# Will this change to a Trainium2 kernel pass its check?

The kernel runs 3 model parts in a row (w2v, aftf, olmo1) on the 8 cores of one Trainium2 chip. It is written with Tile and Bass and kept as a source tree under src/, which a build step joins into one file. The check builds it, runs it in the instruction-level simulator with the race detector on, and compares the outputs with a reference. The source before the change passes.

## The change

~~~diff
--- a/src/aftf/plan.py
+++ b/src/aftf/plan.py
@@ -24,8 +24,8 @@
     **{f"h2_s{h}": (124 * KB + 512 + 512 * h, (128, 8, 32), BF16, 12, 14) for h in range(2)},
     **{f"h2_d{h}": ((127 + 4 * h) * KB, (128, 8, 256), BF16, 10, 14) for h in range(2)},
     **{f"hid2_{h}": ((155 + 2 * h) * KB, (128, 4, 256), BF16, 14, 14) for h in range(2)},
-    **{f"p2_{h}_s{j}": ((165 + 4 * h + 2 * j) * KB, (128, 8, 128), BF16, 14, 15) for h in range(2) for j in range(2)},
-    **{f"p2_{h}_d{j}": ((173 + 4 * h + 2 * j) * KB, (128, 8, 128), BF16, 10, 15) for h in range(2) for j in range(2)},
+    **{f"p2_{h}_s{j}": ((165 + 8 * h + 2 * j) * KB, (128, 8, 128), BF16, 14, 15) for h in range(2) for j in range(2)},
+    **{f"p2_{h}_d{j}": ((169 + 8 * h + 2 * j) * KB, (128, 8, 128), BF16, 10, 15) for h in range(2) for j in range(2)},
     "y2": (42 * KB, (64, 1024), BF16, 15, 17),
     "bo2": (199 * KB, (64, 1024), BF16, 5, 8),
     "bd2": (201 * KB, (64, 1024), BF16, 5, 15),
--- /dev/null
+++ b/src/common/warm.py
@@ -0,0 +1,9 @@
+from src.common.section import section
+def run(K, n):
+    with section(K, "warm") as s:
+        ident = K.A["ident"]
+        for _ in range(n):
+            step = K.nc.tensor.matmul(K.A.bank(7)[:, 0:128], lhsT=ident[:, :], rhs=ident[:, :], start=True, stop=True)
+        s.pe.tick(step)
+        s.last(s.pe, ident, K.A.pair[3])
+
--- a/src/olmo1/plan.py
+++ b/src/olmo1/plan.py
@@ -1,18 +1,18 @@
 from src.common.types import BF16, F32
 KB = 1024
 GATE_AT = (0, 46, 86, 26)
-DOWN_AT = (70, 78, 181, 143)
+DOWN_AT = (70, 78, 181, 165)
 PLAN = {
-    **{f"gate{i}": (GATE_AT[i] * KB, (128, 2, 8, 256), BF16, (2, 2, 12, 15)[i], 16) for i in range(4)},
-    **{f"upw{i}": (GATE_AT[i] * KB + 8 * KB, (128, 2, 8, 256), BF16, (2, 2, 12, 15)[i], 16) for i in range(4)},
-    **{f"dn{i}": (DOWN_AT[i] * KB, (128, 8, 2, 256), BF16, (13, 13, 14, 14)[i], 17) for i in range(4)},
+    **{f"gate{i}": (GATE_AT[i] * KB, (128, 2, 8, 256), BF16, (2, 2, 12, 15)[i], (15, 16, 16, 16)[i]) for i in range(4)},
+    **{f"upw{i}": (GATE_AT[i] * KB + 8 * KB, (128, 2, 8, 256), BF16, (2, 2, 12, 15)[i], (15, 16, 16, 16)[i]) for i in range(4)},
+    **{f"dn{i}": (DOWN_AT[i] * KB, (128, 8, 2, 256), BF16, (13, 13, 14, 16)[i], 17) for i in range(4)},
     "z3_s": (67 * KB, (128, 16, 32), BF16, 15, 16),
     "z3_d": (135 * KB, (128, 8, 512), BF16, 11, 16),
     "sel": (44 * KB, (32, 224), BF16, 14, 17),
     "sel_f": (45 * KB, (32, 224), F32, 14, 14),
     "res3": (20 * KB, (32, 8, 256), BF16, 16, 17),
     **{f"hid3_s{q}": ((62 + q) * KB, (128, 2, 256), BF16, 16, 17) for q in range(4)},
-    **{f"hid3_d{q}": ((102 + 8 * q) * KB, (128, 8, 512), BF16, 16, 17) for q in range(4)},
+    **{f"hid3_d{q}": ((127, 156, 0, 8)[q] * KB, (128, 8, 512), BF16, 16, 17) for q in range(4)},
     "sg0": (193 * KB, (128, 256), F32, 16, 16),
     "sg1": (194 * KB, (128, 256), F32, 16, 16),
     **{f"y3_{i}": (66 * KB + 512 * i, (128, 256), BF16, 17, 17) for i in range(2)},
--- a/src/schedule.py
+++ b/src/schedule.py
@@ -2,7 +2,7 @@
 from src.aftf import groups as aftf_groups
 from src.aftf import load as aftf_load
 from src.aftf import plan as aftf_plan
-from src.common import arena, consts, exchange, finish, mlp, project, stores
+from src.common import arena, consts, exchange, finish, mlp, project, stores, warm
 from src.common.context import Kernel
 from src.olmo1 import down, gateup
 from src.olmo1 import enter as olmo1_enter
@@ -53,10 +53,12 @@
         gather(K, "hA_d", "hA_s")
         attend.steps(K, both, 4)
         mlp.run(K, A, range(4), loads=olmo1_load.gate_up(K, 0) + olmo1_load.gate_up(K, 1))
-        mlp.run(K, A, downs=range(4), beside=both)
+        mlp.run(K, A, downs=range(4))
         scatter(K, "pA_d0", "pA_s0")
-        mlp.run(K, A, downs=range(4, 8), beside=both)
-        scatter(K, "pA_d1", "pA_s1")
+        mlp.run(K, A, downs=range(4, 8))
+        pA = scatter(K, "pA_d1", "pA_s1", later=True)
+        attend.steps(K, both, 5)
+        pA()
         scatter(K, "mixB_d", "mixB_s")
         aftf_load.cast(K)
         olmo1_load.cast(K)
@@ -70,9 +72,9 @@
         project.columns(K, B)
         x1()
         gather(K, "hB_d", "hB_s")
+        warm.run(K, 40)
         mix.run(K, aftf_load.late(K))
         scatter(K, "mix2_d", "mix2_s")
-        stores.send_stripes(K, a["y0_root"], w2v.A.stripes, a["yA"])
         mlp.run(K, B, range(3))
         project.matmuls(K, P)
         project.norm(K, P)
@@ -80,8 +82,9 @@
         for p in (C, D):
             project.columns(K, p)
             gather(K, p.hd, p.h)
+        stores.send_stripes(K, a["y0_root"], w2v.A.stripes, a["yA"])
         mlp.run(K, B, downs=(0, 1, 2, 3))
-    with exchange.round_of(K, 7, "p2_0_d0", "p2_0_d1", "p2_1_d0", "p2_1_d1", "pB_d0", "pB_d1", "z3_d"):
+    with exchange.round_of(K, 3, "p2_0_d0", "p2_0_d1", "z3_d"):
         mlp.run(K, C, range(4), range(4), loads=olmo1_load.down(K, 0) + olmo1_load.down(K, 1))
         scatter(K, "p2_0_d0", "p2_0_s0")
         mlp.run(K, C, downs=range(4, 8))
@@ -95,20 +98,23 @@
         mlp.run(K, B, downs=(6, 7))
         mlp.run(K, D, downs=range(8))
         z3()
-        for name in ("pB_{}0", "pB_{}1", "p2_1_{}0", "p2_1_{}1"):
-            scatter(K, name.format("d"), name.format("s"))
+    with exchange.round_of(K, 7, "hid3_d0", "hid3_d1", "pB_d0", "pB_d1", "p2_1_d0", "p2_1_d1", "res3"):
         gateup.quarter(K, 0, olmo1_load.gate_up(K, 2) + olmo1_load.gate_up(K, 3))
-        gateup.quarter(K, 1)
+        gather(K, "hid3_d0", "hid3_s0")
+        scatter(K, "pB_d0", "pB_s0")
+        scatter(K, "pB_d1", "pB_s1")
+        gateup.quarter(K, 1, olmo1_load.down(K, 2) + olmo1_load.down(K, 3))
+        gather(K, "hid3_d1", "hid3_s1")
+        scatter(K, "p2_1_d0", "p2_1_s0")
+        scatter(K, "p2_1_d1", "p2_1_s1")
+        scatter(K, "res3", "y2c")
+        down.selector(K)
+    with exchange.round_of(K, 6, "hid3_d2", "hid3_d3", "y0_root", "y1_root", "y2_root0", "y2_root1"):
+        for q in (2, 3):
+            gateup.quarter(K, q)
+            gather(K, f"hid3_d{q}", f"hid3_s{q}")
         finish.run(K, B)
         finish.run(K, D)
-    with exchange.round_of(K, 9, "y0_root", "y1_root", "res3", "hid3_d0", "hid3_d1", "hid3_d2", "hid3_d3", "y2_root0", "y2_root1"):
-        scatter(K, "res3", "y2c")
-        down.selector(K)
-        load_(K, "olmo1_4", olmo1_load.down(K, 2) + olmo1_load.down(K, 3))
-        for q in range(4):
-            if q > 1:
-                gateup.quarter(K, q)
-            gather(K, f"hid3_d{q}", f"hid3_s{q}")
         stores.send_stripes(K, a["y0_root"], w2v.B.stripes, a["yB"])
         stores.send_stripes(K, a["y1_root"], ((0, 1), (256, 1)), a["y2"])
         stores.store(K, 0, a["y0_root"])
@@ -120,6 +126,6 @@
         stores.store(K, 2, a[f"y2_root{i}"], 128 * i)
 def gather(K, dst, src, later=False):
     return exchange.gather(K, K.A[dst][:, :, :], K.A[src][:, :, :], later)
-def scatter(K, dst, src):
-    exchange.scatter(K, K.A[dst][:, :, :], K.A[src][:, :, :])
+def scatter(K, dst, src, later=False):
+    return exchange.scatter(K, K.A[dst][:, :, :], K.A[src][:, :, :], later)
 
--- a/src/w2v/attend.py
+++ b/src/w2v/attend.py
@@ -98,4 +98,5 @@
         attend.into(s, (4, 6))
         for _ in range(n):
             attend.step()
+    assert len(attend.copied) == len(attend.flipped) or attend.flipped[-1][1] == 4, "only bank 4 is kept during a pause"
 
~~~

## Review

The change moves tile offsets in two plan files, splits exchange rounds and adds a warm section. Question: what is the full order of sections and rounds in src/schedule.py before the change?

~~~text
$ cat -n src/schedule.py | sed -n '1,80p'
1	from src.aftf import enter, mix, near
2	from src.aftf import groups as aftf_groups
3	from src.aftf import load as aftf_load
4	from src.aftf import plan as aftf_plan
5	from src.common import arena, consts, exchange, finish, mlp, project, stores
6	from src.common.context import Kernel
7	from src.olmo1 import down, gateup
8	from src.olmo1 import enter as olmo1_enter
9	from src.olmo1 import load as olmo1_load
10	from src.olmo1 import plan as olmo1_plan
11	from src.w2v import attend, load, qkv
12	from src.w2v import enter as w2v_enter
13	from src.w2v import config as w2v
14	from src.w2v import plan as w2v_plan
15	from src.w2v.groups import GROUP
16	PLAN = {**consts.PLAN, **w2v_plan.PLAN, **aftf_plan.PLAN, **olmo1_plan.PLAN}
17	def run(tc, ins, outs):
18	    nc = tc.nc
19	    with nc.sbuf_tensor("arena", [128, arena.SIZE // 4], arena.F32) as slab:
20	        K = Kernel(tc, ins, outs, arena.Arena(nc, slab, PLAN))
21	        with tc.manual_schedule():
22	            stages(K)
23	def stages(K):
24	    a, load_ = K.A, K.stream.issue
25	    A, B, (C, D), P = GROUP["A"], GROUP["B"], aftf_groups.STRIPES, aftf_groups.PROJECT
26	    load_(K, "first", load.first(K))
27	    K.read_rank()
28	    load.norm_vectors(K)
29	    consts.make(K)
30	    load_(K, "heads", load.entered(K) + load.heads(K) + aftf_load.positions(K) + load.kept(K))
31	    load.other_vectors(K)
32	    with exchange.round_of(K, 6, "h0_1", "mixA_d", "mixB_d", "hA_d", "pA_d0", "pA_d1"):
33	        load.cast(K, 0, 16)
34	        w2v_enter.run(K)
35	        gather(K, "h0_1", "h0_s")
36	        load.biases(K)
37	        load.cast(K, 16, 39)
38	        near.weigh(K)
39	        qkv.run(K, 0)
40	        near.flip(K)
41	        load.residual(K)
42	        qkv.run(K, 1, load.second(K) + aftf_load.early(K))
43	        aftf_load.vectors(K)
44	        olmo1_load.vectors(K)
45	        aftf_load.biases(K)
46	        both = attend.Attend(K, (w2v.A, w2v.B))
47	        attend.steps(K, both, 12)
48	        scatter(K, "mixA_d", "mixA_s")
49	        attend.steps(K, both, 4)
50	        project.matmuls(K, A)
51	        project.norm(K, A)
52	        project.columns(K, A)
53	        gather(K, "hA_d", "hA_s")
54	        attend.steps(K, both, 4)
55	        mlp.run(K, A, range(4), loads=olmo1_load.gate_up(K, 0) + olmo1_load.gate_up(K, 1))
56	        mlp.run(K, A, downs=range(4), beside=both)
57	        scatter(K, "pA_d0", "pA_s0")
58	        mlp.run(K, A, downs=range(4, 8), beside=both)
59	        scatter(K, "pA_d1", "pA_s1")
60	        scatter(K, "mixB_d", "mixB_s")
61	        aftf_load.cast(K)
62	        olmo1_load.cast(K)
63	    with exchange.round_of(K, 6, "x1_d", "hB_d", "mix2_d", "h2_d0", "h2_d1", "y0_root"):
64	        finish.run(K, A, ("stg2", 0))
65	        enter.run(K, a["yA"])
66	        project.matmuls(K, B)
67	        project.columns(K, aftf_groups.ENTER)
68	        x1 = gather(K, "x1_d", "x1_s", later=True)
69	        project.norm(K, B)
70	        project.columns(K, B)
71	        x1()
72	        gather(K, "hB_d", "hB_s")
73	        mix.run(K, aftf_load.late(K))
74	        scatter(K, "mix2_d", "mix2_s")
75	        stores.send_stripes(K, a["y0_root"], w2v.A.stripes, a["yA"])
76	        mlp.run(K, B, range(3))
77	        project.matmuls(K, P)
78	        project.norm(K, P)
79	        mlp.run(K, B, (3,))
80	        for p in (C, D):
~~~

The change moves tile offsets in two plan files and splits exchange rounds. Question: what do the remaining lines of src/schedule.py order after the round that the change renumbers?

~~~text
$ cat -n src/schedule.py | sed -n '80,130p'
80	        for p in (C, D):
81	            project.columns(K, p)
82	            gather(K, p.hd, p.h)
83	        mlp.run(K, B, downs=(0, 1, 2, 3))
84	    with exchange.round_of(K, 7, "p2_0_d0", "p2_0_d1", "p2_1_d0", "p2_1_d1", "pB_d0", "pB_d1", "z3_d"):
85	        mlp.run(K, C, range(4), range(4), loads=olmo1_load.down(K, 0) + olmo1_load.down(K, 1))
86	        scatter(K, "p2_0_d0", "p2_0_s0")
87	        mlp.run(K, C, downs=range(4, 8))
88	        scatter(K, "p2_0_d1", "p2_0_s1")
89	        mlp.run(K, D, range(4))
90	        finish.run(K, C, ("stg2", 2))
91	        olmo1_enter.run(K, a["y2"])
92	        mlp.run(K, B, downs=(4, 5))
93	        olmo1_enter.columns(K)
94	        z3 = gather(K, "z3_d", "z3_s", later=True)
95	        mlp.run(K, B, downs=(6, 7))
96	        mlp.run(K, D, downs=range(8))
97	        z3()
98	        for name in ("pB_{}0", "pB_{}1", "p2_1_{}0", "p2_1_{}1"):
99	            scatter(K, name.format("d"), name.format("s"))
100	        gateup.quarter(K, 0, olmo1_load.gate_up(K, 2) + olmo1_load.gate_up(K, 3))
101	        gateup.quarter(K, 1)
102	        finish.run(K, B)
103	        finish.run(K, D)
104	    with exchange.round_of(K, 9, "y0_root", "y1_root", "res3", "hid3_d0", "hid3_d1", "hid3_d2", "hid3_d3", "y2_root0", "y2_root1"):
105	        scatter(K, "res3", "y2c")
106	        down.selector(K)
107	        load_(K, "olmo1_4", olmo1_load.down(K, 2) + olmo1_load.down(K, 3))
108	        for q in range(4):
109	            if q > 1:
110	                gateup.quarter(K, q)
111	            gather(K, f"hid3_d{q}", f"hid3_s{q}")
112	        stores.send_stripes(K, a["y0_root"], w2v.B.stripes, a["yB"])
113	        stores.send_stripes(K, a["y1_root"], ((0, 1), (256, 1)), a["y2"])
114	        stores.store(K, 0, a["y0_root"])
115	        stores.store(K, 1, a["y1_root"])
116	        for i in range(2):
117	            down.run(K, i)
118	            stores.send_columns(K, a[f"y2_root{i}"], a[f"y3_{i}"])
119	    for i in range(2):
120	        stores.store(K, 2, a[f"y2_root{i}"], 128 * i)
121	def gather(K, dst, src, later=False):
122	    return exchange.gather(K, K.A[dst][:, :, :], K.A[src][:, :, :], later)
123	def scatter(K, dst, src):
124	    exchange.scatter(K, K.A[dst][:, :, :], K.A[src][:, :, :])
~~~

The prints showed the order of both schedule halves. Question: how does src/common/exchange.py order a round's landing tiles, semaphores and senders?

~~~text
$ cat -n src/common/exchange.py | sed -n '1,40p'
1	from contextlib import contextmanager
2	from concourse import mybir
3	from concourse.replica_groups import get_cc_xor_peer_info
4	from src.common.section import whole
5	from src.common.types import CORES, GROUPS
6	@contextmanager
7	def round_of(K, transfers, *filled):
8	    outs = [whole(K.A[n]) for n in filled]
9	    with K.tc.collective(replica_groups=GROUPS, shared_outs=outs, sems=transfers) as cc:
10	        K.round = (cc, iter(cc.sems))
11	        yield
12	        assert next(K.round[1], None) is None, "the round has transfers left"
13	def send(K, dst, src, later, **how):
14	    cc, sems = K.round
15	    arrived = next(sems)
16	    with K.nc.named_scope("send_" + src.tensor.name):
17	        inc = cc.remote_dma_broadcast_einops(dst, src, remote_sem=arrived, **how)
18	        if later:
19	            return lambda: cc.wait_inc(arrived, inc, acquire=[dst], block_collective=True)
20	        cc.wait_inc(arrived, inc, acquire=[dst])
21	def gather(K, dst, src, later=False):
22	    flat = src if len(src.shape) == 2 else src.rearrange("p k t -> p (k t)")
23	    return send(K, dst, flat, later, repeat="R p c -> S p R c")
24	def scatter(K, dst, src, later=False):
25	    return send(K, dst, src, later, rearrange="R p S c -> S p R c")
26	def to_root(K, dst, parts):
27	    cc, sems = K.round
28	    arrived = next(sems)
29	    for place, src in parts(0):
30	        K.nc.gpsimd.dma_start(out=place, in_=src)
31	    for arm in K.tc.SwitchCoreId([mybir.EngineType.Pool], n=128):
32	        rank = arm.logical % CORES
33	        if rank:
34	            peer = get_cc_xor_peer_info(arm.logical, rank)
35	            for place, src in parts(rank):
36	                cc.remote_dma(place, src, remote_sem=arrived, pid=peer.peer_pid, routing_id=peer.peer_routing_id, dma_engine_mask=peer.peer_dma_mask)
37	        else:
38	            masks = [get_cc_xor_peer_info(arm.logical + r, r).peer_dma_mask for r in range(1, CORES)]
39	            cc.wait_entry_barrier(synchronizes=[whole(dst)])
40	            cc.wait_inc(arrived, len(parts(0)) * sum(m.bit_count() for m in masks), acquire=[whole(dst)])
~~~

The prints showed the order of both schedule halves. Question: how does src/common/arena.py place tiles and check that they share no bytes?

~~~text
$ cat -n src/common/arena.py | sed -n '1,28p'
1	from src.common.types import BF16, F32
2	SIZE = 207 * 1024
3	PAIRS = 4
4	def width(shape, dtype):
5	    n = 4 if dtype == F32 else 2
6	    for d in shape[1:]:
7	        n *= d
8	    return n
9	def check(plan):
10	    rows = [(o, o + width(s, t), a, b, n) for n, (o, s, t, a, b) in plan.items()]
11	    for i, (lo, hi, a, b, n) in enumerate(rows):
12	        assert hi <= SIZE and lo % 32 == 0, f"{n} ends at {hi}"
13	        for lo2, hi2, a2, b2, n2 in rows[:i]:
14	            assert hi <= lo2 or hi2 <= lo or b < a2 or b2 < a, f"{n} and {n2} share bytes in stages {max(a, a2)}..{min(b, b2)}"
15	class Arena:
16	    def __init__(self, nc, slab, plan):
17	        check(plan)
18	        base = nc.lookup_mloc(slab).addr
19	        self.t = {n: nc.alloc_sbuf_tensor_at(n, list(s), t, offset=base + o) for n, (o, s, t, _, _) in plan.items()}
20	        for name, shape in (("y0_root", [1280, 1024]), ("y1_root", [512, 1024]), ("y2_root0", [128, 2048]), ("y2_root1", [128, 2048])):
21	            self.t[name] = nc.dram_tensor(name, shape, BF16)
22	        self.pair = [nc.alloc_psum_tensor(f"pair{i}", [128, 2, 512], F32) for i in range(PAIRS)]
23	    def __getitem__(self, name):
24	        return self.t[name]
25	    def bank(self, i):
26	        return self.pair[i // 2][:, i % 2, :]
27	    def half(self, i):
28	        return self.pair[i // 2][:, i % 2, :].bitcast(BF16)
~~~

The change adds an assertion over copied and flipped at the end of src/w2v/attend.py. Question: when does that assertion hold after the pauses at 12, 4, 4 and 5 steps?

~~~text
$ cat -n src/w2v/attend.py | sed -n '1,80p'
1	from src.common.section import section
2	from src.common.types import ACTF, ALU, AX
3	from src.w2v.config import BLOCK
4	def units(g, b):
5	    q0, n = g.spans[b]
6	    return [(g, b, e, q0 + 128 * i, 128 * i) for i in range(n // 128) for e in range(2)] + [(g, b, None, q0 + n - 64, n - 64)]
7	def pieces(g, b):
8	    q, end = g.spans[b][0], sum(g.spans[b])
9	    while q < end:
10	        stop = min(end, (q // 256 + 1) * 256)
11	        yield q - g.spans[b][0], q // 256, q % 256 // 32, (stop - q) // 32
12	        q = stop
13	class Attend:
14	    def __init__(self, K, groups):
15	        self.K, self.s, self.i = K, None, 0
16	        self.todo = [u for g in groups for b in range(2) for u in units(g, b)]
17	        self.exps, self.scaled, self.flipped, self.copied, self.mixed = [], [], [], [], []
18	    def into(self, s, flips):
19	        assert len(self.flipped) == len(self.copied) or self.flipped[-1][1] in flips, "transposes wait in a bank that is given up"
20	        self.s, self.flips = s, flips
21	    def ends(self, i):
22	        return 0 <= i < len(self.todo) and (i + 1 == len(self.todo) or self.todo[i + 1][:2] != self.todo[i][:2])
23	    def step(self):
24	        K, s, i, n = self.K, self.s, self.i, len(self.todo)
25	        if 0 <= i - 4 < n:
26	            self.copied.append(copy(K, s, self.todo[i - 4], i - 4, *self.flipped[i - 4]))
27	        if i < n:
28	            self.exps.append(weigh(K, s, self.todo[i], i, self.exps[-2:-1], [m for m, _ in self.flipped[i - 4 : i - 3]]))
29	        if 0 <= i - 3 < n:
30	            n_free = len(self.flips) - 1
31	            bank = self.flips[(i - 3) % len(self.flips)]
32	            self.flipped.append(flip(K, s, i - 3, bank, self.scaled[i - 3], self.copied[-1 - n_free : -n_free or None]))
33	        if 0 <= i - 1 < n:
34	            self.scaled.append(scale(K, s, i - 1, self.exps[i - 1]))
35	        if self.ends(i - 4):
36	            self.mixed.append(mix(K, s, *self.todo[i - 4][:2], self.copied[-2:], self.mixed[-1:]))
37	        self.i += 1
38	def weigh(K, s, unit, i, pair_free, p_free):
39	    nc, a = K.nc, K.A
40	    g, b, e, q0, _ = unit
41	    q, kT, pair, p, att = a["q" + g.name], a["kT"], a.pair[i % 2], a[f"p{i % 4}"], a["att1"]
42	    st = att[:, i, :]
43	    s.pe.wait(*pair_free)
44	    for half in range(2):
45	        c = BLOCK * b + 320 * half
46	        for e1 in (0, 1) if e is None else (e,):
47	            rows = slice(64 * e1, 64 * e1 + 64)
48	            out, cols = (pair[rows, half, 0:320], slice(q0, q0 + 64)) if e is None else (pair[:, half, 0:320], slice(q0, q0 + 128))
49	            step = nc.tensor.matmul(out, lhsT=q[rows, cols], rhs=kT[rows, c : c + 320], start=True, stop=True)
50	    s.dve.wait(s.pe.tick(step))
51	    top = s.dve.tick(nc.vector.tensor_reduce(out=st[:, 0:1], in_=pair[:, :, 0:320], axis=AX.XY, op=ALU.max, negate=True))
52	    s.act.wait(top, *p_free)
53	    out = p[:, :].rearrange("p (h c) -> p h c", h=2)
54	    s.last(s.pe, q, kT)
55	    s.last(s.act, pair, att, p)
56	    return s.act.tick(nc.scalar.activation(out=out, in_=pair[:, :, 0:320], func=ACTF.Exp, bias=st[:, 0:1], scale=1.0, accum_out=st[:, 1:2]))
57	def scale(K, s, i, ready):
58	    nc, p, att = K.nc, K.A[f"p{i % 4}"], K.A["att1"]
59	    st = att[:, i, :]
60	    s.dve.wait(ready)
61	    s.dve.wait(s.dve.tick(nc.vector.reciprocal(st[:, 2:3], st[:, 1:2])))
62	    s.last(s.dve, p, att)
63	    return s.dve.tick(nc.vector.tensor_scalar(out=p[:, :], in0=p[:, :], scalar1=st[:, 2:3], scalar2=None, op0=ALU.mult))
64	def flip(K, s, i, bank, ready, bank_free):
65	    nc, p, ps = K.nc, K.A[f"p{i % 4}"], K.A.half(bank)
66	    s.pe.wait(ready, *bank_free)
67	    for r in range(5):
68	        step = nc.tensor.transpose(ps[:, 128 * r : 128 * r + 128], p[:, 128 * r : 128 * r + 128], K.A["ident"][:, :])
69	    s.last(s.pe, p, K.A["ident"], K.A.pair[bank // 2])
70	    return s.pe.tick(step), bank
71	def copy(K, s, unit, i, ready, bank):
72	    nc, a = K.nc, K.A
73	    _, b, e, _, c = unit
74	    cols = a.half(bank)[:, 0:640].rearrange("p (r t) -> p r t", r=5)
75	    clock, put = (s.dve, nc.vector.tensor_copy) if i % 4 == 3 else (s.act, nc.scalar.copy)
76	    clock.wait(ready)
77	    for e1 in (0, 1) if e is None else (e,):
78	        pT, n = a[f"pT{2 * b + e1}"], 64 if e is None else 128
79	        step = put(pT[:, :, c : c + n], cols[:, :, 64 * e1 : 64 * e1 + 64] if e is None else cols)
80	        s.last(clock, pT, a.pair[bank // 2])
~~~

The new hid3_d and dn3 offsets may overlap tiles of the w2v plan. Question: which offsets, shapes and phases does src/w2v/plan.py give its tiles?

~~~text
$ cat -n src/w2v/plan.py | sed -n '1,53p'
1	from src.common.types import BF16, F32
2	KB = 1024
3	PLAN = {
4	    **{f"xt{t}": ((46 + 2 * t) * KB, (128, 1024), BF16, 0, 0) for t in range(5)},
5	    "xe1": (56 * KB, (80, 1024), BF16, 0, 0),
6	    "h0_s": (58 * KB, (128, 8, 80), BF16, 0, 1),
7	    "h0_0": (0, (128, 8, 640), BF16, 0, 1),
8	    "h0_1": (10 * KB, (128, 8, 640), BF16, 0, 1),
9	    "wq1": (121 * KB, (128, 8, 128), BF16, 0, 1),
10	    "wk1": (123 * KB, (128, 8, 128), BF16, 0, 1),
11	    "wv1": (125 * KB, (128, 8, 128), BF16, 0, 1),
12	    "vT": (190 * KB, (128, 640), BF16, 1, 1),
13	    "qA": (135 * KB, (128, 512), BF16, 1, 6),
14	    "qB": (136 * KB, (128, 768), BF16, 1, 6),
15	    "kT": (137 * KB + 512, (128, 1280), BF16, 1, 6),
16	    "v": (140 * KB, (128, 10, 128), BF16, 1, 6),
17	    "p0": (142 * KB + 512, (128, 640), BF16, 2, 6),
18	    "p1": (142 * KB + 1792, (128, 640), BF16, 2, 6),
19	    "p2": (142 * KB + 3072, (128, 640), BF16, 2, 6),
20	    "p3": (142 * KB + 4352, (128, 640), BF16, 2, 6),
21	    **{f"pT{i}": ((181 * KB, 147 * KB + 512)[i // 2] + 4480 * (i % 2), (128, 5, 448), BF16, 2, 6) for i in range(4)},
22	    "wo1": (70 * KB, (128, 8, 1024), BF16, 0, 7),
23	    "wup1": (86 * KB, (128, 8, 512), BF16, 0, 9),
24	    "wdn1": (94 * KB, (128, 4, 1024), BF16, 0, 11),
25	    "xA": (102 * KB, (64, 1024), F32, 0, 8),
26	    "xB": (106 * KB, (96, 1024), F32, 0, 13),
27	    "xAb": (110 * KB, (64, 1024), BF16, 0, 1),
28	    "xBb": (112 * KB, (96, 1024), BF16, 0, 1),
29	    "mixA_s": (114 * KB, (128, 8, 64), BF16, 2, 4),
30	    "mixA_d": (115 * KB, (128, 8, 64), BF16, 0, 4),
31	    "mixB_s": (116 * KB, (128, 8, 96), BF16, 3, 7),
32	    "mixB_d": (117 * KB + 512, (128, 8, 96), BF16, 0, 7),
33	    "hA_s": (121 * KB, (128, 8, 64), BF16, 4, 6),
34	    "hB_s": (122 * KB, (128, 8, 96), BF16, 7, 9),
35	    "hA_d": (127 * KB, (128, 8, 512), BF16, 0, 6),
36	    "hB_d": (143 * KB, (128, 8, 768), BF16, 7, 9),
37	    "hidA": (159 * KB, (128, 4, 512), BF16, 6, 6),
38	    "hidB": (159 * KB, (128, 4, 768), BF16, 9, 11),
39	    **{f"pA_s{h}": (165 * KB + 4096 * h, (128, 8, 256), BF16, 6, 8) for h in range(2)},
40	    **{f"pA_d{h}": (173 * KB + 4096 * h, (128, 8, 256), BF16, 0, 8) for h in range(2)},
41	    **{f"pB_s{h}": (181 * KB + 6144 * h, (128, 8, 384), BF16, 11, 13) for h in range(2)},
42	    **{f"pB_d{h}": (143 * KB + 6144 * h, (128, 8, 384), BF16, 11, 13) for h in range(2)},
43	    "yA": (193 * KB, (64, 1024), BF16, 8, 10),
44	    "yB": (195 * KB, (96, 1024), BF16, 13, 14),
45	    "vec1_b": (199 * KB, (128, 40), BF16, 0, 1),
46	    "vec1": (197 * KB, (128, 40), F32, 0, 13),
47	    "bo1": (66 * KB, (96, 1024), BF16, 0, 1),
48	    "bd1": (68 * KB, (96, 1024), BF16, 0, 13),
49	    "st1": (62 * KB + 512, (128, 6, 16), F32, 0, 1),
50	    "stg1": (197 * KB + 768, (128, 2, 16), F32, 4, 13),
51	    "att1": (63 * KB, (128, 20, 4), F32, 2, 6),
52	    "zg": (64 * KB, (96, 1024), BF16, 4, 7),
53	}
~~~

The mlp calls lose their beside argument in the change. Question: how does src/common/mlp.py use beside, loads and banks?

~~~text
$ cat -n src/common/mlp.py | sed -n '1,58p'
1	from src.common.section import section
2	from src.common.types import ACTF
3	def chunks(T):
4	    n = 8 if 8 * T <= 512 else 4
5	    return [(r, n) for r in range(0, 8, n)]
6	class Banks:
7	    def __init__(self, K, s):
8	        self.K, self.s, self.i, self.emptied = K, s, 0, []
9	    def take(self, n):
10	        self.s.pe.wait(*self.emptied[-2:-1] if self.i > 1 else ())
11	        self.i += 1
12	        return self.K.A.bank(6 + (self.i - 1) % 2)[:, 0:n]
13	    def give(self, mark):
14	        self.emptied.append(mark)
15	        return mark
16	def up(K, s, p, banks, tiles):
17	    nc, a, T = K.nc, K.A, p.T
18	    h, w, hid = a[p.hd], a[p.wup], a[p.hid]
19	    for j in tiles:
20	        for r0, nr in chunks(T):
21	            ps = banks.take(nr * T)
22	            for k in range(8):
23	                cols = h[:, r0 : r0 + nr, T * k : T * k + T]
24	                mm = nc.tensor.matmul(ps, lhsT=w[:, k, 128 * j : 128 * j + 128], rhs=cols, start=k == 0, stop=k == 7)
25	            s.act.wait(s.pe.tick(mm))
26	            b, out = a[p.vec][:, p.bup + j : p.bup + j + 1], hid[:, j, r0 * T : r0 * T + nr * T]
27	            s.last(s.pe, h, w)
28	            s.last(s.act, hid, a[p.vec], a.pair[3])
29	            banks.give(s.act.tick(nc.scalar.activation(out=out, in_=ps, func=ACTF.Gelu_apprx_tanh, bias=b)))
30	            yield
31	def down(K, s, p, banks, tiles):
32	    nc, a, T = K.nc, K.A, p.T
33	    w, hid = a[p.wdn], a[p.hid]
34	    s.pe.wait(*banks.emptied[-1:])
35	    for j in tiles:
36	        for r0, nr in chunks(T):
37	            ps = banks.take(nr * T)
38	            for k in range(4):
39	                mm = nc.tensor.matmul(ps, lhsT=w[:, k, 128 * j : 128 * j + 128], rhs=hid[:, k, r0 * T : r0 * T + nr * T], start=k == 0, stop=k == 3)
40	            e, copy = ((s.dve, nc.vector.tensor_copy), (s.act, nc.scalar.copy))[banks.i % 2]
41	            e.wait(s.pe.tick(mm))
42	            out = a[f"{p.ps}{j // 4}"]
43	            s.last(s.pe, w, hid)
44	            s.last(e, out, a.pair[3])
45	            banks.give(e.tick(copy(out[:, r0 : r0 + nr, T * (j % 4) : T * (j % 4) + T], ps.rearrange("p (s t) -> p s t", t=T))))
46	            yield
47	def run(K, p, ups=(), downs=(), beside=None, loads=()):
48	    a = K.A
49	    with section(K, f"mlp_{p.hid}_{len(ups)}{len(downs)}") as s:
50	        banks = Banks(K, s)
51	        if beside:
52	            beside.into(s, (4,))
53	        for other, steps in ((None, up(K, s, p, banks, ups)), (beside, down(K, s, p, banks, downs))):
54	            for _ in steps:
55	                if banks.i == 1:
56	                    K.stream.put(K, s, loads, (s.pe, 1))
57	                if other:
58	                    other.step()
~~~

src/w2v/attend.py lines 19 to 37 show the bank logic; mlp lines 12, 34 and 45 use banks 6 and 7, while beside takes bank 4. Hazards named: dn2 at 181 KB over pB_s0 and pB_s1, dn3 over p2_0 tiles, hid3_d2 and hid3_d3 over gate0 and upw0, hid3_d0 over h2_d. Question: what does gateup.quarter read, and where does it put loads?

~~~text
$ cat -n src/olmo1/gateup.py | sed -n '1,24p'
1	from src.common.section import section
2	from src.common.types import ACTF, ALU
3	def quarter(K, q, loads=()):
4	    nc, a = K.nc, K.A
5	    z, hid = a["z3_d"], a[f"hid3_s{q}"]
6	    names = (f"gate{q}", f"upw{q}")
7	    with section(K, f"gateup{q}") as s:
8	        for j in range(2):
9	            ps, sg = a.pair[(2 * q + j) % 4], a[f"sg{j}"]
10	            for i, w in enumerate(names):
11	                for c in range(16):
12	                    lhsT = a[w][:, c // 8, c % 8, 128 * j : 128 * j + 128]
13	                    step = nc.tensor.matmul(ps[:, i, 0:256], lhsT=lhsT, rhs=z[:, :, 32 * c : 32 * c + 32], start=c == 0, stop=c == 15)
14	                full = s.pe.tick(step)
15	                if s.pe.n == 1:
16	                    K.stream.put(K, s, loads, full)
17	                if i == 0:
18	                    s.act.wait(full)
19	                    ready = s.act.tick(nc.scalar.activation(out=sg[:, :], in_=ps[:, 0, 0:256], func=ACTF.Silu))
20	            s.dve.wait(full, ready)
21	            done = s.dve.tick(nc.vector.tensor_tensor(out=hid[:, j, :], in0=sg[:, :], in1=ps[:, 1, 0:256], op=ALU.mult))
22	            s.free(done, a.pair[(2 * q + j) % 4], sg)
23	        s.last(s.pe, z, *(a[w] for w in names))
24	        s.last(s.dve, hid)
~~~

The change delays arrivals and adds more rounds. Question: what do the docs say about collective rounds, the entry barrier and block_collective?

~~~text
$ grep -rnE 'block_collective|shared_outs|entry.barrier|wait_inc' docs
(library or docs, not printed)
~~~

The docs grep points to docs/trainium-docs/programming-models/02-tile.md 87, 120 and 328. Question: per 02-tile.md after line 140, what is guaranteed for accesses before and after a section?

~~~text
$ cat -n docs/trainium-docs/programming-models/02-tile.md | sed -n '138,200p'
(library or docs, not printed)
~~~

Lines 13 to 37 of attend.py give 20 units and 24 needed steps if att1 at (128, 20, 4) bounds them. Question: which bank and tiles does mix in attend.py use, and how does steps open its section?

~~~text
$ cat -n src/w2v/attend.py | sed -n '80,100p'
80	        s.last(clock, pT, a.pair[bank // 2])
81	    return clock.tick(step)
82	def mix(K, s, g, b, ready, bank_free):
83	    nc, a, n = K.nc, K.A, g.spans[b][1]
84	    out, mixed = a.bank(5)[:, 0:n], a[f"mix{g.name}_s"]
85	    s.pe.wait(*ready, *bank_free)
86	    for r in range(5):
87	        for e in range(2):
88	            rows, pT = slice(64 * e, 64 * e + 64), a[f"pT{2 * b + e}"]
89	            step = nc.tensor.matmul(out[rows, :], lhsT=a["v"][:, 5 * b + r, rows], rhs=pT[:, r, 0:n], start=r == 0, stop=r == 4)
90	            s.last(s.pe, pT, a["v"])
91	    s.dve.wait(s.pe.tick(step))
92	    for c, h, s0, ns in pieces(g, b):
93	        step = nc.vector.tensor_copy(mixed[:, s0 : s0 + ns, 32 * h : 32 * h + 32], out[:, c : c + 32 * ns].rearrange("p (s i) -> p s i", i=32))
94	    s.last(s.dve, mixed, a.pair[2])
95	    return s.dve.tick(step)
96	def steps(K, attend, n):
97	    with section(K, f"attend{attend.i}") as s:
98	        attend.into(s, (4, 6))
99	        for _ in range(n):
100	            attend.step()
~~~

The unit count follows from spans. attend.py line 98 gives steps banks 4 and 6. Question: which spans, T, pd and at values do the group and config files set?

~~~text
$ grep -rnE 'span|Group\(|sems|stripes|BLOCK =|pd|SimpleNamespace' src
src/schedule.py:75:        stores.send_stripes(K, a["y0_root"], w2v.A.stripes, a["yA"])
src/schedule.py:112:        stores.send_stripes(K, a["y0_root"], w2v.B.stripes, a["yB"])
src/schedule.py:113:        stores.send_stripes(K, a["y1_root"], ((0, 1), (256, 1)), a["y2"])
src/common/section.py:18:    def __init__(self, nc, sems, done):
src/common/section.py:21:        self.clocks = [Clock(self, getattr(nc, e), sem) for e, sem in zip(ENGINES, sems)]
src/common/section.py:38:        s = Section(K.nc, K.sems, done)
src/common/finish.py:9:            pd = a[f"{p.pd}{half}"]
src/common/finish.py:12:                    mm = nc.tensor.matmul(ps[rows, 128 * j : 128 * j + 128], lhsT=pd[:, r, T * j : T * j + T], rhs=a["ident"][:, :], start=r == 0, stop=r == 7)
src/common/finish.py:19:            s.last(s.pe, pd, a["ident"])
src/common/exchange.py:9:    with K.tc.collective(replica_groups=GROUPS, shared_outs=outs, sems=transfers) as cc:
src/common/exchange.py:10:        K.round = (cc, iter(cc.sems))
src/common/exchange.py:14:    cc, sems = K.round
src/common/exchange.py:15:    arrived = next(sems)
src/common/exchange.py:27:    cc, sems = K.round
src/common/exchange.py:28:    arrived = next(sems)
src/common/context.py:11:    sems: list = field(default_factory=list)
src/common/context.py:17:        self.sems = [self.tc.alloc_semaphore("steps_" + e) for e in ENGINES]
src/common/stores.py:3:def send_stripes(K, dst, stripes, src):
src/common/stores.py:5:        return [(rows(dst, first, step, 32 * rank, 32), src[32 * h : 32 * h + 32, :]) for h, (first, step) in enumerate(stripes)]
src/aftf/groups.py:1:from types import SimpleNamespace
src/aftf/groups.py:3:ENTER = SimpleNamespace(T=MINE, at=0, z="zg2", h="x1_s", vec="vec2", gain=GA, bias=BA, banks=(4, 5))
src/aftf/groups.py:4:PROJECT = SimpleNamespace(T=MINE, mix="mix2_d", w="wo2", x="xC", z="zg2", scratch="stg2", row=1, eps=EPS, after="bd2")
src/aftf/groups.py:6:    return SimpleNamespace(
src/aftf/groups.py:8:        wdn="wdn2", ps=f"p2_{h}_s", pd=f"p2_{h}_d", x="xC", y="y2",
src/w2v/config.py:9:    stripes: tuple
src/w2v/config.py:10:    spans: tuple
src/w2v/config.py:13:        return 256 * len(self.stripes)
src/w2v/config.py:16:        return 32 * len(self.stripes)
src/w2v/config.py:17:A = Group("A", ((1, 2), (513, 2)), ((0, 320), (320, 192)))
src/w2v/config.py:18:B = Group("B", ((0, 2), (512, 2), (1024, 1)), ((0, 320), (320, 448)))
src/w2v/groups.py:1:from types import SimpleNamespace
src/w2v/groups.py:6:    return SimpleNamespace(
src/w2v/groups.py:8:        after="bd1", banks=banks, hd=f"h{n}_d", wup="wup1", hid="hid" + n, bup=BUP, wdn="wdn1", ps=f"p{n}_s", pd=f"p{n}_d", y="y" + n, at=0,
src/w2v/attend.py:5:    q0, n = g.spans[b]
src/w2v/attend.py:8:    q, end = g.spans[b][0], sum(g.spans[b])
src/w2v/attend.py:11:        yield q - g.spans[b][0], q // 256, q % 256 // 32, (stop - q) // 32
src/w2v/attend.py:83:    nc, a, n = K.nc, K.A, g.spans[b][1]
src/w2v/load.py:16:        for h, (start, step) in enumerate(g.stripes):
~~~

By line 153 of 02-tile.md, Tile holds back each instruction in the body of a done= section until previous work on that instruction's own tensors is finished. The src grep returned spans of 320 and 192, 320 and 448. Open: slot reuse over five rounds. Question: does the changed kernel pass the check?

## Verdict

1. Bytes: hid3_d0 lies at 127-135 KB, hid3_d1 at 156-164, hid3_d2 and hid3_d3 at 0-16, dn3 at 165-173, p2 at 165-181. Among the earlier owners, h2_d (14), hidB (11), hid2 (14), gate0/upw0 (15) and p2 (15) end before by label.
2. Real order: dn2 (181-189 KB) is loaded in quarter 1 after the pB sends are issued from 181-193. For a section with done=, 02-tile.md has Tile hold back a body instruction until previous work on that instruction's own tensors is finished (line 153), and has tensors which alloc_sbuf_tensor_at placed on shared bytes under different names ordered at the section's edges like one tensor (line 154). gate0 is read in quarter 0, before the fifth round opens over it with shared_outs.
3. Attend: 20 units need 24 steps; 12+4+4+5 is 25. Pauses end on flips 8, 12 and 16, all bank 4 by attend.py 31; mlp takes banks 6 and 7 (mlp.py 12). Flip 18 waits for copy 16. The assertion holds.
4. Rounds: 6, 6, 3, 7, 6 transfers match the sends. The deferred pA wait is taken before the mixB send, and each core has sent pA by then.
5. warm: PE writes bank 7, nothing reads it, pair[3] is listed.
6. Open: collective slot reuse weighs most and likely holds.

Forecast: passes.

## The check

~~~text
tile_stack_w2v_aftf_olmo1.py: 36 modules, 1164 lines
Relative error of output 0 in the simulator: 3.564e-03
Relative error of output 1 in the simulator: 4.761e-03
Relative error of output 2 in the simulator: 5.763e-03
1 passed
~~~

## What the pass rests on

The run passed with relative errors of 3.564e-03, 4.761e-03 and 5.763e-03, which answers the question on the changed kernel. hid3_d2 and hid3_d3 reuse the bytes of gate0 and upw0. Question: does the result depend on the last round opening behind quarter 0?

hid3_d2 and hid3_d3 land at 0-16 KB, on gate0 and upw0. The last round opens after quarter 0, so its ready signal, which lists both landing tiles, waits for the matmuls that read gate0 and upw0 there. The patch opens both tiles in the fourth round, ahead of quarter 0, and sends them in it. The ready signal then precedes those reads. A peer's quarter 2 reads z3_d, exchanged in the third round, and its own gate2 and upw2, so its send should be unordered with this core's reads in quarter 0: a data race.

~~~diff
--- a/src/schedule.py
+++ b/src/schedule.py
@@ -98,7 +98,7 @@
         mlp.run(K, B, downs=(6, 7))
         mlp.run(K, D, downs=range(8))
         z3()
-    with exchange.round_of(K, 7, "hid3_d0", "hid3_d1", "pB_d0", "pB_d1", "p2_1_d0", "p2_1_d1", "res3"):
+    with exchange.round_of(K, 9, "hid3_d0", "hid3_d1", "hid3_d2", "hid3_d3", "pB_d0", "pB_d1", "p2_1_d0", "p2_1_d1", "res3"):
         gateup.quarter(K, 0, olmo1_load.gate_up(K, 2) + olmo1_load.gate_up(K, 3))
         gather(K, "hid3_d0", "hid3_s0")
         scatter(K, "pB_d0", "pB_s0")
@@ -109,10 +109,10 @@
         scatter(K, "p2_1_d1", "p2_1_s1")
         scatter(K, "res3", "y2c")
         down.selector(K)
-    with exchange.round_of(K, 6, "hid3_d2", "hid3_d3", "y0_root", "y1_root", "y2_root0", "y2_root1"):
         for q in (2, 3):
             gateup.quarter(K, q)
             gather(K, f"hid3_d{q}", f"hid3_s{q}")
+    with exchange.round_of(K, 4, "y0_root", "y1_root", "y2_root0", "y2_root1"):
         finish.run(K, B)
         finish.run(K, D)
         stores.send_stripes(K, a["y0_root"], w2v.B.stripes, a["yB"])
~~~

Data race: the race detector stops the run with a RaceCondition between a peer's remote write of hid3_d2 or hid3_d3 and a matmul of quarter 0 that reads gate0 or upw0. The build itself likely succeeds.

~~~text
tile_stack_w2v_aftf_olmo1.py: 36 modules, 1164 lines
E   concourse.bass_interp.WorkerRaceCondition: Worker process crashed during simulation: 2 (exit code 1), 3 (exit code 1), 4 (exit code 1), 5 (exit code 1), 6 (exit code 1), 7 (exit code 1)
E   Worker 2 raised bass_rust.RaceCondition: Multi-core race on timed_kernel/hid3_d2_224: prior op issued by core 1, current op issued by core 3 (detected on core 1)
E   WRITE(timed_kernel/hid3_d2_224) without proper synchronization with prior op READ(timed_kernel/gate0_201) which is core 1 PE instruction #985, but this WRITE is only synchronized with core 1 PE instructions through #977.
E   Prior Instruction I-2641 :  PE Matmult out=[dt.float32@pair0_set:[[1024, 128], [1, 256]]] in=[dt.bfloat16@timed_kernel/z3_d_214_set+224:[[4096, 128], [512, 8], [1, 32]], dt.bfloat16@timed_kernel/gate0_201_set+1792:[[4096, 128], [1, 128]]] start_tensor_calc=False stop_tensor_calc=False tile_size=(128, 128) tile_position=(0, 0)  layer=timed_kernel/gateup0
E   Current Instruction I-2940 :  PL RemoteDMABroadcastHostgenTriggerAnt wait:S[DMAHOSTGEN3_88]>=96 out=[dt.bfloat16@timed_kernel/hid3_d2_224_set:[[4096, 128], [1, 4096]]] in=[dt.bfloat16@timed_kernel/hid3_s2_220_set:[[512, 128], [1, 512]]] contiguous_bytes=1024 remote_sem=118 remote_sem_name=collective_5_88 local_sem_update=SyncUpdate(sync_type='semaphore', id=135, ant_name='DMAHOSTGEN3_88', update_mode='sem-add-imm', update_value=16, update_reg=None) src_stride_d=0 src_stride_i=262144 src_stride_j=0 dst_stride_s=1024 dst_stride_i=262144 dst_stride_j=0 dim_i=128 dim_j=1 dst_shared=False cce=0 cce_dtype=0 replica_group_size=8 port_peer_only=False  layer=timed_kernel/send_timed_kernel/hid3_s2_220
E   Prior READ AP: PhysicalAccessPattern(ap=[[4096, 128], [1, 128]], offset=1792, dtype=dt.bfloat16, dynamic_ap_info=None, memref='timed_kernel/gate0_201', memsetref='timed_kernel/gate0_201_set', shape_register=None, bass_ap=None)
E   Current WRITE AP: PhysicalAccessPattern(ap=[[4096, 128], [1, 512]], offset=1536, dtype=dt.bfloat16, dynamic_ap_info=None, memref='timed_kernel/hid3_d2_224', memsetref='timed_kernel/hid3_d2_224_set', shape_register=None, bass_ap=None)
E   Shadow view of prior READ:257
E   Shadow view of current WRITE:1736
E   Prior Instruction Traceback:
E     File "test_sim_stack_w2v_aftf_olmo1.py", line 1161, in test_tile_stack_w2v_aftf_olmo1
E       _rtest()
E     File "test_sim_stack_w2v_aftf_olmo1.py", line 867, in test_tile_stack_w2v_aftf_olmo1
E       _ret = tile_stack_w2v_aftf_olmo1_kernel(tc, ins, outs)
E     File "src/main.py:6, in tile_stack_w2v_aftf_olmo1_kernel
E       schedule__run(tc, ins, outs)
E     File "src/schedule.py:22, in schedule__run
E       schedule__stages(K)
E     File "src/schedule.py:102, in schedule__stages
E       olmo1_gateup__quarter(K, 0, olmo1_load__gate_up(K, 2) + olmo1_load__gate_up(K, 3))
E     File "src/olmo1/gateup.py:13, in olmo1_gateup__quarter
E       step = nc.tensor.matmul(ps[:, i, 0:256], lhsT=lhsT, rhs=z[:, :, 32 * c : 32 * c + 32], start=c == 0, stop=c == 15)
E   Current Instruction Traceback:
E     File "test_sim_stack_w2v_aftf_olmo1.py", line 1161, in test_tile_stack_w2v_aftf_olmo1
E       _rtest()
E     File "test_sim_stack_w2v_aftf_olmo1.py", line 867, in test_tile_stack_w2v_aftf_olmo1
E       _ret = tile_stack_w2v_aftf_olmo1_kernel(tc, ins, outs)
E     File "src/main.py:6, in tile_stack_w2v_aftf_olmo1_kernel
E       schedule__run(tc, ins, outs)
E     File "src/schedule.py:22, in schedule__run
E       schedule__stages(K)
E     File "src/schedule.py:114, in schedule__stages
E       schedule__gather(K, f"hid3_d{q}", f"hid3_s{q}")
E     File "src/schedule.py:128, in schedule__gather
E       return common_exchange__gather(K, K.A[dst][:, :, :], K.A[src][:, :, :], later)
E     File "src/common/exchange.py:23, in common_exchange__gather
E       return common_exchange__send(K, dst, flat, later, repeat="R p c -> S p R c")
E     File "src/common/exchange.py:17, in common_exchange__send
E       inc = cc.remote_dma_broadcast_einops(dst, src, remote_sem=arrived, **how)
E     File "concourse/tile.py", line 989, in remote_dma_broadcast_einops
E     File "concourse/bass.py", line 830, in remote_dma_broadcast_einops
E   (The other workers' errors are in this exception's `raised`, and on stderr.)
1 failed
~~~

## Why

The changed src/olmo1/plan.py places hid3_d2 at 0 KB and hid3_d3 at 8 KB, on the bytes of gate0 and upw0. In the changed src/schedule.py the round that lists both in shared_outs opens after gateup.quarter 0, which reads those weights, and the run passed. The broken run listed both in the round opened before quarter 0. The race detector then reported core 3's write of hid3_d2 as unsynchronized with core 1's matmul read of gate0. That bears out the round placement for gate0. The runs do not isolate hid3_d3, the attend pause, the warm section or the other moved tiles.

To carry away: both versions that passed opened the round listing hid3_d2 after the sections that use the earlier tiles on its bytes; the version that opened it before quarter 0's reads of gate0 raced.

Read before the verdict: src/schedule.py:1-80, src/schedule.py:80-130, src/common/exchange.py:1-40, src/common/arena.py:1-28, src/w2v/attend.py:1-80, src/w2v/plan.py:1-53, src/common/mlp.py:1-58, src/olmo1/gateup.py:1-24, docs/trainium-docs/programming-models/02-tile.md:138-200, src/w2v/attend.py:80-100.
